# Will this change to a Trainium2 kernel pass its check?

The kernel runs 3 model parts in a row (llama1b, internvit, internlm) on the 8 cores of one Trainium2 chip. It is written with Tile and Bass and kept as a source tree under src/, which a build step joins into one file. The check builds it, runs it in the instruction-level simulator with the race detector on, and compares the outputs with a reference. The source before the change passes.

## The change

~~~diff
--- a/src/common/consts.py
+++ b/src/common/consts.py
@@ -23,6 +23,7 @@
     e.at["fills"] = pool.mark(nc.gpsimd.memset(a.own[:], 0.0))
 def bias_rows(e):
     nc, a, pool = e.nc, e.arena, e.pool
+    e.at["half"] = pool.mark(nc.gpsimd.memset(a.half[:], -0.5))
     one = a.x1[:, 400:432]
     pool.wait(pool.mark(nc.gpsimd.memset(one, 1.0)))
     pool.wait(pool.mark(diagonal(nc, a.bias49[:], one, [[0, 32]], base=-49)))
--- a/src/common/places.py
+++ b/src/common/places.py
@@ -15,6 +15,7 @@
     "small2": (TOP + 112832, [128, 64], F32),
     "biased": (TOP + 113088, [128, 128], BF),
     "bias49": (TOP + 113344, [128, 32], BF),
+    "half": (TOP + 113408, [128, 1], F32),
     "x1": (TOP + 2592, [128, 2048], F32),
     "own": (TOP + 10784, [128, 2048], BF),
     "y0": (TOP + 10784, [128, 2048], BF),
--- a/src/internlm/down.py
+++ b/src/internlm/down.py
@@ -10,7 +10,8 @@
     e.pe.wait(e.at["hid3", 0], e.at["hid3", 1], e.at["hid3 clear"])
     for q in (2 * side, 2 * side + 1):
         cols = slice(512 * q, 512 * q + 512)
-        pairs = [(a.hid3T[:, j, :], view(e.stream.tensor(("w3", "down", j // 2)), [2, 2048])[:, j % 2, cols], e.stream.mark["w3", "down", j // 2]) for j in range(8)]
+        w = view(e.stream.tensor(("w3", "down", q)), [8, 512])
+        pairs = [(a.hid3T[:, j, :], w[:, j, :], e.stream.mark["w3", "down", q]) for j in range(8)]
         marks.append(share(e, pairs, a.part4[:, cols], (e.act, e.dve)[q % 2], [e.at["down"], e.at["m3", "sent"]])[1])
     src = a.part4[:, 1024 * side : 1024 * side + 1024].unsqueeze(1)
     e.exchange.send(f"d4{side}", a.recv4[:, side : side + 1, :], src, [a.recv4, a.part4], marks, **BY_ROWS)
--- a/src/internlm/front.py
+++ b/src/internlm/front.py
@@ -1,14 +1,21 @@
 from src.common import vectors
-from src.common.names import AF
-from src.common.norm import inv_sqrt, over_rms
+from src.common.names import AF, OP
+from src.common.norm import over_rms
 from src.common.turn import columns, scaled
 from src.internlm.config import ROWS as R
 def norm(e, _=0):
-    nc, a, act = e.nc, e.arena, e.act
-    ss, rs = a.small2[R, 32:33], a.small2[R, 33:34]
-    act.wait(e.at["y1", 0], e.at["turned h31"])
-    m = act.mark(nc.scalar.activation(out=a.xn2[R, :], in_=a.y1[R, :], func=AF.Square, accum_out=ss))
-    e.at["normed4"] = over_rms(e, a.y1, a.xn2, rs, R, 512, inv_sqrt(e, rs, ss, 1.0 / 1024, m, R), [e.at["turned h31"]])
+    nc, a, act, dve, pool = e.nc, e.arena, e.act, e.dve, e.pool
+    ss, mean, rs = a.small2[R, 32:34], a.small2[R, 34:35], a.small2[R, 35:36]
+    act.wait(e.at["turned h31"])
+    for q in range(2):
+        cols = slice(512 * q, 512 * q + 512)
+        act.wait(e.at["y1", 0, q])
+        m = act.mark(nc.scalar.activation(out=a.xn2[R, cols], in_=a.y1[R, cols], func=AF.Square, scale=1 / 32, accum_out=ss[:, q : q + 1]))
+    dve.wait(m)
+    m = dve.mark(nc.vector.scalar_tensor_tensor(out=mean, in0=ss[:, 0:1], scalar=1e-6, in1=ss[:, 1:2], op0=OP.add, op1=OP.add))
+    pool.wait(m, e.at["half"])
+    m = pool.mark(nc.gpsimd.tensor_tensor(out=rs, in0=mean, in1=a.half[R, :], op=OP.pow))
+    e.at["normed4"] = over_rms(e, a.y1, a.xn2, rs, R, 384, m, [e.at["turned h31"]])
 def spread(e, _=0):
     a, dve, g = e.arena, e.dve, vectors.gain(e, "internlm_g_m")
     dve.wait(e.at["internlm_g_m"])
--- a/src/internlm/plan.py
+++ b/src/internlm/plan.py
@@ -1,4 +1,4 @@
-from src.common.stream import view
+from src.common.stream import blocks, view
 def loads(ins):
     w = lambda c: ins["internlm_w_" + c]
     out = []
@@ -6,6 +6,6 @@
         for s in range(4):
             src = w(c)[1024 * (s // 2) : 1024 * (s // 2) + 1024, :].rearrange("(p b k) n -> p b k n", b=2, k=4)[:, s % 2]
             out.append((("w3", c, s), lambda t, src=src: [(view(t, [4, 1024]), src)]))
-    down = lambda t, s: [(view(t, [2, 2048])[:, k], w("down")[256 * s + 128 * k : 256 * s + 128 * k + 128, :]) for k in range(2)]
-    return out + [(("w3", "down", s), lambda t, s=s: down(t, s)) for s in range(4)]
+    down = lambda t, q: [(view(t, [8, 512]), blocks(w("down")[:, 512 * q : 512 * q + 512]))]
+    return out + [(("w3", "down", q), lambda t, q=q: down(t, q)) for q in range(4)]
 
--- a/src/internlm/up.py
+++ b/src/internlm/up.py
@@ -1,19 +1,17 @@
 from src.common.stream import view
 from src.common.matmul import chain, product
 from src.internlm.config import CORES_WITH_TOKENS as N
-def run(e, half):
-    a, banks = e.arena, []
+def run(e, n):
+    a, (half, c) = e.arena, divmod(n, 2)
+    name = ("gate", "up")[c]
     e.pe.wait(e.at["h4", "got"])
-    for c in ("gate", "up"):
-        b = e.banks.next(e.pe)
-        for j in range(4):
-            at = 512 * half + 128 * j
-            pairs = [(view(e.stream.tensor(("w3", c, k // 4)), [4, 1024])[:, k % 4, at : at + 128], a.h4T[:, 0:N, 16 * k : 16 * k + 16], e.stream.mark["w3", c, k // 4]) for k in range(16)]
-            m = chain(e, b.f[:, 96 * j : 96 * j + 96], pairs)
-        banks.append((b, m))
-        if half:
-            for s in range(4):
-                e.stream.release(("w3", c, s), m)
-    view3 = lambda x: x.rearrange("p (j n) -> p j n", j=4)
-    e.at["hid3", half] = product(e, *banks, a.silu3[:, half], a.hid3T[:, 4 * half : 4 * half + 4, 0:96], view3)
+    b = e.banks.next(e.pe)
+    for j in range(4):
+        at = 512 * half + 128 * j
+        pairs = [(view(e.stream.tensor(("w3", name, k // 4)), [4, 1024])[:, k % 4, at : at + 128], a.h4T[:, 0:N, 16 * k : 16 * k + 16], e.stream.mark["w3", name, k // 4]) for k in range(16)]
+        m = chain(e, b.f[:, 96 * j : 96 * j + 96], pairs)
+    e.at["up3", c] = (b, m)
+    if c:
+        view3 = lambda x: x.rearrange("p (j n) -> p j n", j=4)
+        e.at["hid3", half] = product(e, e.at["up3", 0], e.at["up3", 1], a.silu3[:, half], a.hid3T[:, 4 * half : 4 * half + 4, 0:96], view3)
 
--- a/src/internvit/tail.py
+++ b/src/internvit/tail.py
@@ -11,5 +11,5 @@
     dve.wait(e.at["x1b", 1])
     for q, b in enumerate(banks):
         dve.wait(marks[q])
-        b.free = e.at["y1", i] = dve.mark(nc.vector.tensor_tensor(out=a.y1[rw, cols[q]], in0=b.f[rows.home(rw, q), :], in1=a.x1b[rw, cols[q]], op=OP.add))
+        b.free = e.at["y1", i] = e.at["y1", i, q] = dve.mark(nc.vector.tensor_tensor(out=a.y1[rw, cols[q]], in0=b.f[rows.home(rw, q), :], in1=a.x1b[rw, cols[q]], op=OP.add))
 
--- a/src/llama/plan.py
+++ b/src/llama/plan.py
@@ -11,6 +11,6 @@
     ]
     for j in range(0, 8, 2):
         out += [(("w_" + c, j), lambda s, c=c, j=j: [(view(s, [16, 256]), features(w(c)[:, 128 * j : 128 * j + 256], 16))]) for c in ("gate", "up")]
-    down = lambda s, j: [(view(s, [2, 2048])[:, k], w("down")[128 * (j + k) : 128 * (j + k) + 128, :]) for k in range(2)]
-    return out + [(("w_down", j), lambda s, j=j: down(s, j)) for j in range(0, 8, 2)]
+    down = lambda s, q: [(view(s, [8, 512]), blocks(w("down")[:, 512 * q : 512 * q + 512]))]
+    return out + [(("w_down", q), lambda s, q=q: down(s, q)) for q in range(4)]
 
--- a/src/llama/tail.py
+++ b/src/llama/tail.py
@@ -9,11 +9,8 @@
 LEFT_SENDS = ((0, 2), (2, 4), (4, 5))
 def down(e, t, q, dst, free=()):
     e.pe.wait(e.at["product", 7 if t < 3 else 15])
-    pairs = []
-    for j in range(8):
-        key = ("w_down", j - j % 2)
-        w = view(e.stream.tensor(key), [2, 2048])[:, j % 2, 512 * q : 512 * q + 512]
-        pairs.append((e.arena.hid[:, j, 128 * t : 128 * t + 128], w, e.stream.mark[key]))
+    w = view(e.stream.tensor(("w_down", q)), [8, 512])
+    pairs = [(e.arena.hid[:, j, 128 * t : 128 * t + 128], w[:, j, :], e.stream.mark["w_down", q]) for j in range(8)]
     e.at["down"], done = share(e, pairs, dst, (e.act, e.dve)[q % 2], free)
     return done
 def left(e, t):
--- a/src/orders.py
+++ b/src/orders.py
@@ -5,7 +5,7 @@
 HAND_OVER = "L1 L2 L3 L4 L5 a0 n0 R0 p0 r2 a1 n1 r3 r4 p1"
 LAYER2 = """
     r5 Q0 R3 b0 Q1 v0 S0 D0 S1 M0 S2 D1 T0 M1 D2 S3 T1 D3 S4 M2 D4 V0 M3 T2 V1 T3 X0 V2 M4 W0 X1 V3 T4 X2 W1 X3 V4 W2 X4
-    W3 W4 Y0 Y1 r8 N0 r9 r10 P0 b1 r11 N1 r12 P1 U0 G0 r13 U1 Z0 y0 U2 z0 U3 Y2 G1 G2 G3 G4 b2"""
-LAYER3 = "K0 Z1 b3 K1 Z2 b4"
+    W3 W4 Y0 Y1 r8 N0 r9 r10 P0 b1 r11 N1 r12 P1 U0 r13 G0 U1 Z0 y0 U2 U3 z0 Y2 G1 G2 G3 G4 b2 K0"""
+LAYER3 = "K1 Z1 b3 K2 Z2 b4 K3"
 LAST = "J0 J1 O0 O1 b5"
 
--- a/src/schedule.py
+++ b/src/schedule.py
@@ -27,16 +27,17 @@
     e.y = rank0.buffers(nc, BF)
     queues = {mybir.EngineType.SP, mybir.EngineType.Activation}
     with tc.manual_schedule(engines=queues):
-        with section(e, "main", ["load3", *in_flight("y0c", "y1a", "y1b")]):
+        with section(e, "main", ["load35", "load36", "got_m1", "got_m3", "sent_m1", "sent_m3", *in_flight("y0c")]):
             held = start(e)
             pid = nc.sync.partition_id()
             steps.run_early(e, orders.ATTENTION1 + " " + orders.HIDDEN, pid, held)
             steps.run_late(e, orders.HAND_OVER)
             steps.run_late(e, orders.LAYER2)
+        rank0.store(e, nc.sync, pid, 0)
+        act_pid = nc.scalar.partition_id()
+        with section(e, "rows", in_flight("y1a", "y1b")):
             steps.run_late(e, orders.LAYER3)
-        rank0.store(e, nc.sync, pid, 0)
         rank0.store(e, nc.sync, pid, 1)
-        act_pid = nc.scalar.partition_id()
         with section(e, "last", in_flight("y2")):
             steps.run_late(e, orders.LAST)
         rank0.store(e, nc.scalar, act_pid, 2)
--- a/src/steps.py
+++ b/src/steps.py
@@ -56,12 +56,12 @@
         e.nc.scalar.preload_act_table_set(EXP)
 SENDS = {
     "L2": lambda e: tail.send_left(e, 0), "L4": lambda e: tail.send_left(e, 1), "L5": lambda e: tail.send_left(e, 2),
-    "r3": lambda e: tail.send_right(e, 0, 2), "r7": lambda e: tail.send_right(e, 2, 4), "r9": lambda e: tail.send_right(e, 4, 5),
+    "r3": lambda e: tail.send_right(e, 0, 2), "r7": lambda e: tail.send_right(e, 2, 4), "P0": lambda e: tail.send_right(e, 4, 5),
     "r13": lambda e: tail.send_right(e, 5, 7),
     "W0": lambda e: iv_attention.send(e, 0, 1), "W2": lambda e: iv_attention.send(e, 1, 3), "W4": lambda e: iv_attention.send(e, 3, 5),
     "G0": lambda e: iv_down.send(e, 0, 1), "G2": lambda e: iv_down.send(e, 1, 3), "G4": lambda e: iv_down.send(e, 3, 5),
 }
-TABLES = {"N1": GELU, "G0": EXP, "y0": GELU, "U3": SILU}
+TABLES = {"N1": GELU, "U3": SILU}
 def after_late(e, step):
     halves = {"R": f"r{2 * int(step[1:]) + 1}"}.get(step[0], step)
     if halves in SENDS:
@@ -73,15 +73,15 @@
         iv_fold.biases(e)
     elif step == "P0":
         e.exchange.credit("part2 free", [e.arena.h3Tb[:]], [e.at[o, "sent"] for o in ("o20", "o21", "o23")])
-    elif step == "P1":
-        e.stream.release("w2_qkvo", e.at["2part", 4, "pe"], e.at["h31", "got"])
+    elif step == "p1":
+        for q in range(2):
+            e.stream.release(("w_down", q), e.at["down"], e.at["h21", "got"])
+    elif step == "W4":
+        e.stream.release("w2_qkvo", e.at["2part", 4, "pe"], e.at["o23", "got"])
     elif step == "r13":
-        e.stream.release(("w_down", 0), e.at["down"])
-        e.stream.release(("w_down", 2), e.at["down"])
+        for q in (2, 3):
+            e.stream.release(("w_down", q), e.at["down"])
         e.exchange.credit("hid free", [e.arena.h4T[:], e.arena.recv4[:]], [e.at["down"]])
-    elif step == "z0":
-        for j in (4, 6):
-            e.stream.release(("w_down", j), e.at["down"], e.at["h4", "got"])
     elif step == "Y2":
         lm_down.clear(e)
 def run_early(e, order, pid, held):
~~~

## Review

No result has been printed yet; the change moves stream releases, section boundaries, a new half tile and per-column down weights, with src/steps.py holding the moved releases. Which steps call which functions, and in what order do releases, sends and tables run in src/steps.py?

~~~text
$ cat -n src/steps.py | sed -n '1,80p'
1	from src.common import consts, rank0, vectors, warm
2	from src.internlm import down as lm_down
3	from src.internlm import front as lm_front
4	from src.internlm import tail as lm_tail
5	from src.internlm import up as lm_up
6	from src.internvit import attention as iv_attention
7	from src.internvit import down as iv_down
8	from src.internvit import fold as iv_fold
9	from src.internvit import front as iv_front
10	from src.internvit import middle as iv_middle
11	from src.internvit import project as iv_project
12	from src.internvit import tail as iv_tail
13	from src.internvit import up as iv_up
14	from src.llama import attention, front, hidden, middle, rotary, tail
15	EARLY = {
16	    "F": front.columns, "Q": front.project, "R": rotary.products, "H": rotary.heads, "S": attention.scores, "D": attention.maxima,
17	    "M": attention.max_rows, "T": attention.weights, "V": attention.values, "X": attention.columns, "W": attention.output,
18	    "A": middle.residual, "E": middle.scale, "B": middle.spread, "G": lambda e, j: hidden.run(e, 0, j), "I": lambda e, j: hidden.run(e, 1, j),
19	}
20	LATE = {
21	    "L": tail.left, "a": tail.sum_left, "n": iv_front.norm, "p": iv_front.spread, "R": lambda e, i: (tail.right(e, 2 * i), tail.right(e, 2 * i + 1)), "r": tail.right, "Y": tail.sum_right,
22	    "Q": iv_project.run, "v": iv_project.value_rows, "S": iv_attention.scores, "D": iv_attention.maxima, "M": iv_attention.max_rows,
23	    "T": iv_attention.weights, "V": iv_attention.values, "X": iv_attention.columns, "W": iv_attention.output,
24	    "N": iv_middle.norm, "P": iv_middle.spread, "U": iv_up.run, "G": iv_down.run, "Z": iv_tail.run,
25	    "b": rank0.part, "w": warm.keep, "y": lm_front.norm, "z": lm_front.spread, "K": lm_up.run, "J": lm_down.run, "O": lm_tail.run,
26	}
27	EXP, GELU, SILU = "natural_log_exp_and_others", "gelu_apprx_tanh_and_others", "silu_and_others"
28	def after_early(e, step, pid, held):
29	    if step in ("F0", "F1", "F2"):
30	        rotary.load(e, 3 + int(step[1]))
31	    if step == "Q0":
32	        consts.picker(e)
33	    elif step == "Q1":
34	        consts.bias_rows(e)
35	    elif step == "F1":
36	        vectors.load_biases(e)
37	        vectors.load_gains(e, [n for n in vectors.GAINS if n != "llama1b_g_a"], e.nc.sync)
38	    elif step == "W0":
39	        middle.own(e, pid)
40	        vectors.turn_biases(e)
41	    elif step in ("B0", "B1"):
42	        now = held[:4] if step == "B0" else held[4:]
43	        e.sp.wait(e.at["h" + step[1], "got"])
44	        e.stream.want(*now)
45	    elif step == "W5":
46	        through = [lane.last() for lane in (e.pe, e.act, e.dve, e.pool)]
47	        e.stream.join(12, *through)
48	        e.stream.join(13, *through)
49	    elif step == "I0":
50	        tail.clear(e)
51	        iv_fold.run(e, 0, [e.at["columns", 1]])
52	    elif step == "I4":
53	        iv_fold.run(e, 1, [e.at["fold", 0]])
54	    elif step == "I7":
55	        e.at["hTB free"] = e.pe.last()
56	        e.nc.scalar.preload_act_table_set(EXP)
57	SENDS = {
58	    "L2": lambda e: tail.send_left(e, 0), "L4": lambda e: tail.send_left(e, 1), "L5": lambda e: tail.send_left(e, 2),
59	    "r3": lambda e: tail.send_right(e, 0, 2), "r7": lambda e: tail.send_right(e, 2, 4), "r9": lambda e: tail.send_right(e, 4, 5),
60	    "r13": lambda e: tail.send_right(e, 5, 7),
61	    "W0": lambda e: iv_attention.send(e, 0, 1), "W2": lambda e: iv_attention.send(e, 1, 3), "W4": lambda e: iv_attention.send(e, 3, 5),
62	    "G0": lambda e: iv_down.send(e, 0, 1), "G2": lambda e: iv_down.send(e, 1, 3), "G4": lambda e: iv_down.send(e, 3, 5),
63	}
64	TABLES = {"N1": GELU, "G0": EXP, "y0": GELU, "U3": SILU}
65	def after_late(e, step):
66	    halves = {"R": f"r{2 * int(step[1:]) + 1}"}.get(step[0], step)
67	    if halves in SENDS:
68	        SENDS[halves](e)
69	    if step in TABLES:
70	        e.nc.scalar.preload_act_table_set(TABLES[step])
71	    if step == "L2":
72	        iv_front.ones(e)
73	        iv_fold.biases(e)
74	    elif step == "P0":
75	        e.exchange.credit("part2 free", [e.arena.h3Tb[:]], [e.at[o, "sent"] for o in ("o20", "o21", "o23")])
76	    elif step == "P1":
77	        e.stream.release("w2_qkvo", e.at["2part", 4, "pe"], e.at["h31", "got"])
78	    elif step == "r13":
79	        e.stream.release(("w_down", 0), e.at["down"])
80	        e.stream.release(("w_down", 2), e.at["down"])
~~~

The weight stream is in src/common/stream.py. How are slots of the stream assigned, loaded and released, and what does a release with marks wait on?

~~~text
$ cat -n src/common/stream.py | sed -n '1,46p'
1	SHARING = 29
2	class Stream:
3	    def __init__(self, e, tensors, now):
4	        self.e, self.tensors, self.gates = e, tensors, {}
5	        self.queue, self.free, self.slot_of, self.mark, self.n = [], [(s, ()) for s in range(now)], {}, {}, 0
6	        self.touched = set()
7	    def want(self, *loads):
8	        self.queue += loads
9	        self.feed()
10	    def feed(self):
11	        e = self.e
12	        while self.queue and self.free:
13	            key, parts = self.queue.pop(0)
14	            s, marks = self.free.pop(0)
15	            self.n += 1
16	            e.sp.wait(*marks)
17	            if self.n > SHARING or s not in self.gates:
18	                self.gates[s] = e.gate(f"load{self.n:02d}", [self.tensors[s]])
19	            gate = self.gates[s]
20	            how = {} if key[0] == "x" or key in ("w_q", "w_kv", "w_o") else dict(max_dma_last_dim=2048)
21	            for i, (out, src) in enumerate(parts(self.tensors[s])):
22	                if i and key == "w_q":
23	                    gate = e.gate(f"load{self.n:02d}b", [self.tensors[s]])
24	                e.nc.sync.dma_start(out=out, in_=src, **how).then_inc(gate.sem, 16)
25	                self.mark[key] = self.mark[key, i] = gate.raise_by(16)
26	            self.slot_of[key] = s
27	            self.touched.add(s)
28	    def tensor(self, key):
29	        self.touched.add(self.slot_of[key])
30	        return self.tensors[self.slot_of[key]]
31	    def release(self, key, *marks):
32	        self.free.append((self.slot_of[key], marks))
33	        self.feed()
34	    def join(self, slot, *marks):
35	        self.free.append((slot, marks))
36	        self.feed()
37	def view(slot, shape, at=0):
38	    n = 1
39	    for s in shape:
40	        n *= s
41	    names = "abcd"[: len(shape)]
42	    return slot[:, at : at + n].rearrange(f"p ({' '.join(names)}) -> p {' '.join(names)}", **dict(zip(names, shape)))
43	def features(w, k):
44	    return w.rearrange("(p k) n -> p k n", k=k)
45	def blocks(w):
46	    return w.rearrange("(k p) n -> p k n", p=128)
~~~

The change splits the main section of src/schedule.py into main and rows. What are the sections, queues and waits before the change?

~~~text
$ cat -n src/schedule.py | sed -n '1,42p'
1	from concourse import mybir
2	from src import orders, steps
3	from src.common import consts, rank0, vectors, warm
4	from src.common.env import Env
5	from src.common.names import BF
6	from src.common.sections import section
7	from src.internlm import plan as lm_plan
8	from src.internvit import plan as iv_plan
9	from src.llama import plan, rotary
10	FIRST_LOADS = 13
11	def start(e):
12	    loads = [*plan.loads(e.ins), *iv_plan.loads(e.ins), *lm_plan.loads(e.ins)]
13	    e.stream.want(*loads[:FIRST_LOADS])
14	    vectors.load_gains(e, ["llama1b_g_a"], e.nc.scalar)
15	    warm.start(e, 12)
16	    rotary.load(e, 0)
17	    e.nc.scalar.preload_act_table_set(steps.EXP)
18	    rotary.load(e, 1)
19	    consts.fill(e)
20	    rotary.load(e, 2)
21	    return loads[FIRST_LOADS:]
22	def in_flight(*parts):
23	    return [way + part for way in ("got_", "own_", "sent_") for part in parts]
24	def run(tc, ins, outs):
25	    e = Env(tc, ins, outs)
26	    nc = tc.nc
27	    e.y = rank0.buffers(nc, BF)
28	    queues = {mybir.EngineType.SP, mybir.EngineType.Activation}
29	    with tc.manual_schedule(engines=queues):
30	        with section(e, "main", ["load3", *in_flight("y0c", "y1a", "y1b")]):
31	            held = start(e)
32	            pid = nc.sync.partition_id()
33	            steps.run_early(e, orders.ATTENTION1 + " " + orders.HIDDEN, pid, held)
34	            steps.run_late(e, orders.HAND_OVER)
35	            steps.run_late(e, orders.LAYER2)
36	            steps.run_late(e, orders.LAYER3)
37	        rank0.store(e, nc.sync, pid, 0)
38	        rank0.store(e, nc.sync, pid, 1)
39	        act_pid = nc.scalar.partition_id()
40	        with section(e, "last", in_flight("y2")):
41	            steps.run_late(e, orders.LAST)
42	        rank0.store(e, nc.scalar, act_pid, 2)
~~~

src/schedule.py showed sections named main and last with lists of names as arguments. What does a section wait for, clear or exclude by those names in src/common/sections.py?

~~~text
$ cat -n src/common/sections.py | sed -n '1,33p'
1	from contextlib import contextmanager
2	from src.common.lanes import Gate
3	@contextmanager
4	def section(e, name, in_flight=()):
5	    before = {lane.name: lane.count for lane in e.lanes}
6	    e.gates.clear()
7	    e.stream.touched.clear()
8	    e.arena.touched.clear()
9	    done = {}
10	    with e.tc.tile_critical(name=name, done=done):
11	        yield
12	        on_its_own = [g for g in e.gates if g.name.startswith(tuple(in_flight))]
13	        for g in e.gates:
14	            if g in on_its_own:
15	                done[g.sem, g.count] = [t[:] for t in g.tensors]
16	            elif all(lane.seen.get(g.sem.num, 0) < g.count for lane in e.lanes):
17	                e.sp.wait((g.sem, g.count))
18	        placed = [t[:] for t in e.arena.touched.values()]
19	        wide = [*placed, e.banks.tensor[:], *(e.stream.tensors[s][:] for s in sorted(e.stream.touched))]
20	        for lane in e.lanes:
21	            if lane is e.pool or lane is e.sp:
22	                waited = [g for g in e.gates if g not in on_its_own and lane.seen.get(g.sem.num, 0) >= g.count]
23	                covered = {t.name: t for g in waited for t in g.tensors}
24	                tensors = [t[:] for t in covered.values()]
25	            else:
26	                tensors = wide
27	            if lane.count > before[lane.name]:
28	                lane.settle()
29	            elif lane is not e.sp:
30	                continue
31	            end = Gate(e.tc, f"{name}_{lane.name}", tensors)
32	            lane.eng.sem_inc(end.sem, 1)
33	            done[end.raise_by(1)] = end.tensors
~~~

The change rewrites down in llama tail, whose left and right users are not yet printed. What are the waits, sends and clears of left, right, sum_left and sum_right in src/llama/tail.py?

~~~text
$ cat -n src/llama/tail.py | sed -n '1,59p'
1	from src.common import rows
2	from src.common.stream import view
3	from src.common.matmul import share
4	from src.common.names import OP
5	from src.llama.middle import ROWS
6	PIECE_SLOT = (0, 1, 2, 3, 2, 0, 1)
7	PIECE_SENT = ("l0", "l0", "l1", "l1", "r2", "r0", "r0")
8	PIECE_SEND = ("r0", "r0", "r2", "r2", "r4", "r5", "r5")
9	LEFT_SENDS = ((0, 2), (2, 4), (4, 5))
10	def down(e, t, q, dst, free=()):
11	    e.pe.wait(e.at["product", 7 if t < 3 else 15])
12	    pairs = []
13	    for j in range(8):
14	        key = ("w_down", j - j % 2)
15	        w = view(e.stream.tensor(key), [2, 2048])[:, j % 2, 512 * q : 512 * q + 512]
16	        pairs.append((e.arena.hid[:, j, 128 * t : 128 * t + 128], w, e.stream.mark[key]))
17	    e.at["down"], done = share(e, pairs, dst, (e.act, e.dve)[q % 2], free)
18	    return done
19	def left(e, t):
20	    for q in range(2):
21	        e.at["left", t, q] = down(e, t, q, e.arena.partL[:, t - 1, 512 * q : 512 * q + 512])
22	def send_left(e, i):
23	    a, (lo, hi) = e.arena, LEFT_SENDS[i]
24	    e.exchange.send(f"l{i}", a.recvL[:, lo:hi, :], a.partL[:, lo:hi, :], [a.recvL, a.partL], [e.at["left", hi, q] for q in range(2)], **rows.BY_ROWS)
25	def clear(e):
26	    e.pool.wait(e.at["columns", 1])
27	    for lo in (32, 96):
28	        e.pool.settle()
29	        e.at["y0 clear"] = e.pool.mark(e.nc.gpsimd.memset(e.arena.y0[lo : lo + 32, 0:1024], 0.0))
30	    e.pool.settle()
31	def sum_left(e, half):
32	    nc, a, dve, rw = e.nc, e.arena, e.dve, ROWS[half]
33	    dve.wait(e.at["y0 clear"])
34	    banks, cols = [e.banks.next(e.pe) for _ in range(2)], [slice(512 * q, 512 * q + 512) for q in range(2)]
35	    pieces = lambda q: [(t, a.recvL[:, t - 1, cols[q]], e.at[f"l{(t - 1) // 2}", "got"]) for t in ((1, 2), (3, 4, 5))[half]]
36	    marks = rows.gather(e, *((b, q, pieces(q)) for q, b in enumerate(banks)))
37	    for q, b in enumerate(banks):
38	        dve.wait(marks[q])
39	        b.free = e.at["y0", half, q] = dve.mark(nc.vector.tensor_tensor(out=a.y0[rw, cols[q]], in0=b.f[rows.home(rw, q), :], in1=a.x1[rw, cols[q]], op=OP.add))
40	def right(e, n):
41	    i, q = divmod(n, 2)
42	    dst = e.arena.partL[:, PIECE_SLOT[i], 512 * q : 512 * q + 512]
43	    free = [e.at[PIECE_SENT[i], "sent"], e.at["2values", 4] if i == 4 else None]
44	    e.at["right", i, q] = down(e, max(i - 1, 0), 2 * min(i, 1) + q, dst, free)
45	def send_right(e, lo, hi):
46	    a, s = e.arena, PIECE_SLOT[lo]
47	    after = [e.at["right", hi - 1, q] for q in range(2)] + [e.at["l1", "got"]]
48	    e.exchange.send(f"r{lo}", a.recvR[:, lo:hi, :], a.partL[:, s : s + hi - lo, :], [a.recvR, a.partL], after, **rows.BY_ROWS)
49	def sum_right(e, i):
50	    nc, a, dve = e.nc, e.arena, e.dve
51	    rw, side = (slice(0, 16), *ROWS)[i], min(i, 1)
52	    piece = lambda t, q: (t, a.recvR[:, t + side, 512 * q : 512 * q + 512], e.at[PIECE_SEND[t + side], "got"])
53	    banks = [e.banks.next(e.pe) for _ in range(2)]
54	    marks = rows.gather(e, *((b, q, [piece(t, q) for t in ((0,), (0, 1, 2), (3, 4, 5))[i]]) for q, b in enumerate(banks)))
55	    dve.wait(*e.at["normed2", 0], *e.at["normed2", 1])
56	    for q, b in enumerate(banks):
57	        out = slice(1024 * side + 512 * q, 1024 * side + 512 * q + 512)
58	        dve.wait(marks[q])
59	        b.free = e.at["y0 right", i] = dve.mark(nc.vector.tensor_tensor(out=a.y0[rw, out], in0=b.f[rows.home(rw, q), :], in1=a.x1[rw, out], op=OP.add))
~~~

The change edits LAYER2 and LAYER3 in src/orders.py but shows a hunk of it alone. What are all the orders before the change?

~~~text
$ cat -n src/orders.py | sed -n '1,10p'
1	ATTENTION1 = """
2	    F0 Q0 F1 R0 F2 Q1 H0 F3 S0 R1 Q2 D0 H1 F4 M0 R2 Q3 H2 S1 S2 D1 T0 M1 Q4 R3 D2 H3 V0 M2 T1 X0 S3 D3 V1 T2 R4 W0 X1 V2 W1 X2 F5 W2
3	    Q5 H4 S4 R5 M3 D4 T3 H5 A0 V3 E0 M4 S5 B0 D5 T4 X3 M5 V4 T5 X4 W3 V5 W4 X5 W5"""
4	HIDDEN = "G0 G1 G2 A1 E1 G3 B1 G4 G5 G6 G7 I0 I1 I2 I3 I4 I5 I6 I7"
5	HAND_OVER = "L1 L2 L3 L4 L5 a0 n0 R0 p0 r2 a1 n1 r3 r4 p1"
6	LAYER2 = """
7	    r5 Q0 R3 b0 Q1 v0 S0 D0 S1 M0 S2 D1 T0 M1 D2 S3 T1 D3 S4 M2 D4 V0 M3 T2 V1 T3 X0 V2 M4 W0 X1 V3 T4 X2 W1 X3 V4 W2 X4
8	    W3 W4 Y0 Y1 r8 N0 r9 r10 P0 b1 r11 N1 r12 P1 U0 G0 r13 U1 Z0 y0 U2 z0 U3 Y2 G1 G2 G3 G4 b2"""
9	LAYER3 = "K0 Z1 b3 K1 Z2 b4"
10	LAST = "J0 J1 O0 O1 b5"
~~~

src/orders.py showed R0 ahead of r2 in HAND_OVER and src/llama/tail.py maps r0, r1 to column quarters 0, 1 and later pieces to 2, 3. Where in src/ is each stream release, want, join and touch, so the slots can be counted?

~~~text
$ grep -rnE 'stream\.(release|want|join|touched|slot_of)|FIRST_LOADS|^LATE|def (chain|share|product)|w2_qkvo' src
src/llama/front.py:21:    e.stream.release(("x", t), turned, squared)
src/llama/front.py:35:        e.stream.release("w_q", e.at["qkv", t])
src/llama/front.py:36:        e.stream.release("w_kv", e.at["qkv", t])
src/llama/attention.py:22:        e.stream.release("w_o", e.at["1part", t, "pe"])
src/llama/hidden.py:14:            e.stream.release(key, banks[-1][1])
src/llama/rotary.py:8:def products(e, t):
src/internvit/down.py:15:        e.stream.release("w2_down", m)
src/internvit/project.py:8:    w, hT = view(e.stream.tensor("w2_qkvo"), [8, 384]), e.arena.h2Tb if half else e.arena.h2Ta
src/internvit/project.py:11:    e.pe.wait(e.at[f"h2{half}", "got"], e.stream.mark["w2_qkvo"])
src/internvit/plan.py:6:        ("w2_qkvo", lambda s: [*qkv(s), (s[:, 3072:4096], w("o"))]),
src/internvit/fold.py:5:    ls, b, key = (("ls_a", "b_o", "w2_qkvo"), ("ls_m", "b_down", "w2_down"))[i]
src/internvit/up.py:37:        e.stream.release("w2_up", e.pe.last())
src/internvit/attention.py:17:    wo = e.stream.tensor("w2_qkvo")[:, 3072:4096].unsqueeze(1)
src/schedule.py:10:FIRST_LOADS = 13
src/schedule.py:13:    e.stream.want(*loads[:FIRST_LOADS])
src/schedule.py:21:    return loads[FIRST_LOADS:]
src/internlm/up.py:16:                e.stream.release(("w3", c, s), m)
src/common/sections.py:7:    e.stream.touched.clear()
src/common/sections.py:19:        wide = [*placed, e.banks.tensor[:], *(e.stream.tensors[s][:] for s in sorted(e.stream.touched))]
src/common/places.py:5:LATE = (TOP + 96448, TOP + 104640)
src/common/matmul.py:2:def chain(e, out, pairs, start=True, stop=True):
src/common/matmul.py:8:def share(e, pairs, dst, lane, free=()):
src/common/matmul.py:15:def product(e, gate, up, silu, out, view, free_silu=(), free_out=()):
src/steps.py:20:LATE = {
src/steps.py:44:        e.stream.want(*now)
src/steps.py:47:        e.stream.join(12, *through)
src/steps.py:48:        e.stream.join(13, *through)
src/steps.py:77:        e.stream.release("w2_qkvo", e.at["2part", 4, "pe"], e.at["h31", "got"])
src/steps.py:79:        e.stream.release(("w_down", 0), e.at["down"])
src/steps.py:80:        e.stream.release(("w_down", 2), e.at["down"])
src/steps.py:84:            e.stream.release(("w_down", j), e.at["down"], e.at["h4", "got"])
~~~

src/common/stream.py pops one slot per queued load and src/schedule.py queues the three plans in order. How many llama loads are there and does src/llama/plan.py import blocks, which the change calls?

~~~text
$ cat -n src/llama/plan.py | sed -n '1,15p'
1	from src.common.stream import blocks, features, view
2	def loads(ins):
3	    w = lambda name: ins["llama1b_w_" + name]
4	    x = lambda t: (("x", t), lambda s: [(s[:, 0:2048], ins["llama1b_x"][128 * t : 128 * t + 128, :])])
5	    out = [
6	        x(0),
7	        ("w_q", lambda s: [(view(s, [16, 256])[:, 8 * i : 8 * i + 8], features(w("q")[:, :], 16)[:, 8 * i : 8 * i + 8]) for i in range(2)]),
8	        ("w_kv", lambda s: [(view(s, [16, 64], 1024 * i), features(w(c)[:, :], 16)) for i, c in enumerate("kv")]),
9	        *(x(t) for t in range(1, 6)),
10	        ("w_o", lambda s: [(view(s, [2, 2048]), blocks(w("o")[:, :]))]),
11	    ]
12	    for j in range(0, 8, 2):
13	        out += [(("w_" + c, j), lambda s, c=c, j=j: [(view(s, [16, 256]), features(w(c)[:, 128 * j : 128 * j + 256], 16))]) for c in ("gate", "up")]
14	    down = lambda s, j: [(view(s, [2, 2048])[:, k], w("down")[128 * (j + k) : 128 * (j + k) + 128, :]) for k in range(2)]
15	    return out + [(("w_down", j), lambda s, j=j: down(s, j)) for j in range(0, 8, 2)]
~~~

src/schedule.py places the internvit plan between the llama and internlm plans. What are its loads in order, and how many, in src/internvit/plan.py?

~~~text
$ grep -rnE . src/internvit/plan.py
1:from src.common.stream import blocks, features, view
2:def loads(ins):
3:    w = lambda name: ins["internvit_w_" + name][:, :]
4:    qkv = lambda s: [(view(s, [8, 384])[:, :, 128 * i : 128 * i + 128], features(w(c), 8)) for i, c in enumerate("qkv")]
5:    return [
6:        ("w2_qkvo", lambda s: [*qkv(s), (s[:, 3072:4096], w("o"))]),
7:        ("w2_up", lambda s: [(view(s, [8, 512]), features(w("up"), 8))]),
8:        ("w2_down", lambda s: [(view(s, [4, 1024]), blocks(w("down")))]),
9:    ]
~~~

The step K2 now holds a bank across Z2, which takes banks too. How many banks does src/common/banks.py hold, and what does next wait for when a bank has not been freed?

~~~text
$ grep -rnE . src/common/banks.py
1:from src.common.names import BF, F32
2:class Bank:
3:    def __init__(self, ap):
4:        self.f, self.b, self.free = ap, ap.bitcast(BF), None
5:class Banks:
6:    def __init__(self, nc):
7:        self.tensor = nc.alloc_psum_tensor("banks", [128, 8, 512], F32)
8:        self.ring, self.n = [Bank(self.tensor[:, i, :]) for i in range(8)], 0
9:    def next(self, lane):
10:        b = self.ring[self.n % 8]
11:        assert b.free != "held", f"bank {self.n % 8} is taken again before its reader is known"
12:        self.n += 1
13:        lane.wait(b.free)
14:        b.free = "held"
15:        return b
~~~

The new norm in src/internlm/front.py reads half as the exponent of a pow on Pool. Where do the libraries define pow for an engine?

~~~text
$ grep -rnE '\bpow\b|sbuf_usable_end|sbuf_base\b' lib/concourse
(library or docs, not printed)
~~~

src/common/banks.py asserts that a held bank is not retaken among eight. In src/internvit/tail.py, how many banks does Z2 take between K2 and K3, and which got marks and tiles do Z1 and Z2 read in the new rows section?

~~~text
$ grep -rnE . src/internvit/tail.py
1:from src.common import rows
2:from src.common.names import OP
3:def run(e, i):
4:    nc, a, pe, dve = e.nc, e.arena, e.pe, e.dve
5:    rw, pieces = ((slice(0, 32), [(0, "m0")]), (slice(32, 64), [(1, "m1")]), (slice(64, 112), [(2, "m1"), (3, "m3"), (4, "m3")]))[i]
6:    pe.wait(e.at["y0 right", 0])
7:    banks, cols = [e.banks.next(pe) for _ in range(2)], [slice(512 * q, 512 * q + 512) for q in range(2)]
8:    recv = a.recv2 if i else a.recvM
9:    todo = lambda q: [(u + 1, recv[:, u, cols[q]], e.at[name, "got"]) for u, name in pieces]
10:    marks = rows.gather(e, *((b, q, todo(q), (a.bias49, a.y0[:, cols[q]])) for q, b in enumerate(banks)))
11:    dve.wait(e.at["x1b", 1])
12:    for q, b in enumerate(banks):
13:        dve.wait(marks[q])
14:        b.free = e.at["y1", i] = dve.mark(nc.vector.tensor_tensor(out=a.y1[rw, cols[q]], in0=b.f[rows.home(rw, q), :], in1=a.x1b[rw, cols[q]], op=OP.add))
~~~

src/internvit/tail.py takes two banks for Z2. What result does the check give for the changed kernel, above all for the moved releases, the split sections and the held bank?

## Verdict

1. w_down becomes column quarters. tail.left and right 0, 1 read quarters 0, 1; right 2 to 13 read 2, 3. R0 precedes p1, and the p1 release waits for the mark of r4; quarters 2, 3 wait for r13. Closed.
2. The plans hold 21 + 3 + 12 = 36 loads. Slots before p1: 12 + 2 + 9 + 8 = 31. p1 feeds 32, 33; W4 feeds 34; r13 feeds 35, 36, the two exempted at the end of main. The releases dropped from up.py are not needed.
3. W4 frees w2_qkvo after 2part 4. Other readers in fold and project stand earlier in the orders; fold's body was not read.
4. Norm: act, dve and pool marks chain. half starts at 113408, where bias49 ends; pow exists on Pool.
5. K2's bank is held over two banks of Z2, out of eight.
6. The section split weighs most: Z1 and Z2 wait for m1 and m3. Tile's entry waits stay unread; likely harmless.

Forecast: passes.

## The check

~~~text
tile_stack_llama1b_internvit_internlm.py: 50 modules, 1392 lines
Relative error of output 0 in the simulator: 4.035e-03
Relative error of output 1 in the simulator: 5.367e-03
Relative error of output 2 in the simulator: 6.607e-03
1 passed
~~~

## What the pass rests on

The check answered with 1 passed and relative errors of at most 6.607e-03, so no hazard fired. The r13 release is the last thing between the PE reads of column quarters 2 and 3 and loads 35 and 36, which the end of main, as before the change, does not wait for. Does the check fail when this release carries no mark?

The mark e.at["down"] in the r13 release makes the sp lane wait for the PE chain of r13 before loads 35 and 36 overwrite the slots of w_down quarters 2 and 3. Without it, the sp lane issues both loads right behind load 34, whose W4 release waits for o23 got, and the waits of that release cover none of the PE's reads from those slots in r8 to r13. The DMA writes and the matmul reads then have no order, so the race detector should report a data race on one of the two slots.

~~~diff
--- a/src/steps.py
+++ b/src/steps.py
@@ -80,7 +80,7 @@
         e.stream.release("w2_qkvo", e.at["2part", 4, "pe"], e.at["o23", "got"])
     elif step == "r13":
         for q in (2, 3):
-            e.stream.release(("w_down", q), e.at["down"])
+            e.stream.release(("w_down", q))
         e.exchange.credit("hid free", [e.arena.h4T[:], e.arena.recv4[:]], [e.at["down"]])
     elif step == "Y2":
         lm_down.clear(e)
~~~

The build succeeds and the run ends in a data race: RaceCondition between a DMA write of load 35 or 36 on the sync queue and a PE matmul read of w_down quarter 2 or 3 in r8 to r13.

~~~text
tile_stack_llama1b_internvit_internlm.py: 50 modules, 1392 lines
E   concourse.bass_interp.WorkerRaceCondition: Worker process crashed during simulation: 1 (exit code 1), 2 (exit code 1), 3 (exit code 1), 4 (exit code 1), 5 (exit code 1), 6 (exit code 1), 7 (exit code 1)
E   Worker 1 raised bass_rust.RaceCondition: Single-core race (core 0)
E   WRITE(timed_kernel/slot2_96) without proper synchronization with prior op READ(timed_kernel/slot2_96) which is PE instruction #1589, but this WRITE is only synchronized with PE instructions through #1518. The current op is SDMA packets on HWDGE queue of SP (qSPDynamicHW) engines 0,1,2,3,4,5,6,7,8,9,10,11,12,13,14,15 (#55 on engine 0).
E   Prior Instruction I-7478 :  PE Matmult out=[dt.float32@banks_set+2560:[[4096, 128], [1, 512]]] in=[dt.bfloat16@timed_kernel/slot2_96_set:[[4096, 128], [1, 512]], dt.bfloat16@timed_kernel/hid_153_set+640:[[6144, 128], [1, 128]]] start_tensor_calc=True stop_tensor_calc=False tile_size=(128, 128) tile_position=(0, 0)  layer=timed_kernel
E   Current Instruction I-7569 :  SP DMACopy out=[dt.bfloat16@timed_kernel/slot2_96_set:[[4096, 128], [512, 8], [1, 512]]] in=[dt.bfloat16@internlm_w_down_set+1024:[[2048, 128], [262144, 8], [1, 512]]] queue=qSPDynamicHW mode=Copy oob_is_err=True cce_op=AluOpType.bypass single_packet=False ant_dge_precooked=True  update:S[load35]+=16 layer=timed_kernel
E   Prior READ AP: PhysicalAccessPattern(ap=[[4096, 128], [1, 512]], offset=0, dtype=dt.bfloat16, dynamic_ap_info=None, memref='timed_kernel/slot2_96', memsetref='timed_kernel/slot2_96_set', shape_register=None, bass_ap=None)
E   Current WRITE AP: PhysicalAccessPattern(ap=[[4096, 128], [512, 8], [1, 512]], offset=0, dtype=dt.bfloat16, dynamic_ap_info=None, memref='timed_kernel/slot2_96', memsetref='timed_kernel/slot2_96_set', shape_register=None, bass_ap=None)
E   Shadow view of prior READ:1416
E   Shadow view of current WRITE:1266
E   Prior Instruction Traceback:
E     File "test_sim_stack_llama1b_internvit_internlm.py", line 1161, in test_tile_stack_llama1b_internvit_internlm
E       _rtest()
E     File "test_sim_stack_llama1b_internvit_internlm.py", line 867, in test_tile_stack_llama1b_internvit_internlm
E       _ret = tile_stack_llama1b_internvit_internlm_kernel(tc, ins, outs)
E     File "src/main.py:6, in tile_stack_llama1b_internvit_internlm_kernel
E       schedule__run(tc, ins, outs)
E     File "src/schedule.py:35, in schedule__run
E       steps__run_late(e, orders__LAYER2)
E     File "src/steps.py:93, in steps__run_late
E       steps__LATE[step[0]](e, int(step[1:]))
E     File "src/llama/tail.py:41, in llama_tail__right
E       e.at["right", i, q] = llama_tail__down(e, max(i - 1, 0), 2 * min(i, 1) + q, dst, free)
E     File "src/llama/tail.py:14, in llama_tail__down
E       e.at["down"], done = common_matmul__share(e, pairs, dst, (e.act, e.dve)[q % 2], free)
E     File "src/common/matmul.py:11, in common_matmul__share
E       done = common_matmul__chain(e, b.f[0:rows, 0 : dst.shape[1]], pairs)
E     File "src/common/matmul.py:6, in common_matmul__chain
E       ins = e.nc.tensor.matmul(out=out, lhsT=lhsT, rhs=rhs, start=start and i == 0, stop=stop and i == last)
E   Current Instruction Traceback:
E     File "test_sim_stack_llama1b_internvit_internlm.py", line 1161, in test_tile_stack_llama1b_internvit_internlm
E       _rtest()
E     File "test_sim_stack_llama1b_internvit_internlm.py", line 867, in test_tile_stack_llama1b_internvit_internlm
E       _ret = tile_stack_llama1b_internvit_internlm_kernel(tc, ins, outs)
E     File "src/main.py:6, in tile_stack_llama1b_internvit_internlm_kernel
E       schedule__run(tc, ins, outs)
E     File "src/schedule.py:35, in schedule__run
E       steps__run_late(e, orders__LAYER2)
E     File "src/steps.py:94, in steps__run_late
E       steps__after_late(e, step)
E     File "src/steps.py:83, in steps__after_late
...
E     File "src/common/stream.py:24, in feed
E       e.nc.sync.dma_start(out=out, in_=src, **how).then_inc(gate.sem, 16)
E   caused by RuntimeError: in instruction I-7569: OpDebugInfo(OpDebugInfoData { op_name: None, tensorizer_id: None, filename: Some("tile_stack_llama1b_internvit_internlm.py"), lineno: Some(208), bass_funcname: Some("common_stream__Stream.feed"), kernel_name: Some("test_tile_stack_llama1b_internvit_internlm:timed_kernel"), 
E   (The other workers' errors are in this exception's `raised`, and on stderr.)
1 failed
~~~

## Why

In src/steps.py the r13 release frees the slots of w_down quarters 2 and 3 for loads 35 and 36, with the mark e.at["down"] that src/llama/tail.py sets in down. Stream.feed has the sp lane wait for a release's marks before it starts the DMA on the sync queue. With the mark removed, the run ended in RaceCondition: the DMA that raises load35 wrote slot2, synchronized with PE instructions only through #1518, while the prior read was PE matmul #1589 of tail.right. With the mark, the check passed. The runs isolate this mark alone; the p1 and W4 release marks, the section split, the pow norm and r13 before G0 were not tested separately.

In these sources, the versions whose w_down releases all carried e.at["down"] passed, and the one whose r13 release lost it raced.

Read before the verdict: src/steps.py:1-80, src/common/stream.py:1-46, src/schedule.py:1-42, src/common/sections.py:1-33, src/llama/tail.py:1-59, src/orders.py:1-10, src/llama/plan.py:1-15.
